# Will this change to a Trainium2 kernel pass its check?

The kernel runs 3 model parts in a row (llama1b, internvit, internlm) on the 8 cores of one Trainium2 chip. It is written with Tile and Bass and kept as a source tree under src/, which a build step joins into one file. The check builds it, runs it in the instruction-level simulator with the race detector on, and compares the outputs with a reference. The source before the change passes.

## The change

~~~diff
--- a/src/common/collect.py
+++ b/src/common/collect.py
@@ -18,17 +18,14 @@
                 arrivals = sum(route(base, r)[0].bit_count() * len(pieces(r)) for r in range(CORES))
                 handle.wait_inc(handle.sems[0], arrivals, acquire=[whole])
 class Collector:
-    def __init__(self, k, name, out):
-        self.k, self.out, self.tiles = k, out, out.shape[0] // 128
-        self.parts = {}
-        self.name = name
-    def send(self, cols, parts):
-        whole = self.k.nc.dram_tensor(f"{self.name}_{cols.start}", [self.out.shape[0], cols.stop - cols.start], BF16)
-        view = whole[:, :].rearrange("(j r i) f -> r j i f", j=self.tiles, r=CORES)
-        to_first(self.k, whole[:, :], lambda rank: [(view[rank, j : j + n], t[row : row + n * RUN, :]) for t, row, j, n in parts])
-        self.parts[cols.start] = whole, cols
-        return whole
-    def store(self, start):
-        nc, (whole, cols) = self.k.nc, self.parts[start]
-        nc.sync.dma_start(out=self.out[:, cols], in_=whole[:, :], cond=nc.sync.partition_id() == 0)
+    def __init__(self, k, name, out, width):
+        self.k, self.out, self.tiles, self.width = k, out, out.shape[0] // 128, width
+        self.whole = [k.nc.dram_tensor(f"{name}_{b}", [out.shape[0], width], BF16) for b in range(out.shape[1] // width)]
+    def send(self, block, parts):
+        whole = self.whole[block][:, :]
+        view = whole.rearrange("(j r i) f -> r j i f", j=self.tiles, r=CORES)
+        to_first(self.k, whole, lambda rank: [(view[rank, j : j + n], t[row : row + n * RUN, :]) for t, row, j, n in parts])
+    def store(self, block):
+        nc, cols = self.k.nc, slice(block * self.width, (block + 1) * self.width)
+        nc.sync.dma_start(out=self.out[:, cols], in_=self.whole[block][:, :], cond=nc.sync.partition_id() == 0)
 
--- a/src/internlm/plan.py
+++ b/src/internlm/plan.py
@@ -1,7 +1,7 @@
 from src.internlm.config import D, HID, KD, KH
 PLAN = [
     ("m.w_gate0", 8 * HID, 2, "l.up1b", "m.up"), ("m.w_up0", 8 * HID, 2, "l.up1b", "m.up"), ("m.w_gate1", 8 * HID, 2, "l.down1", "m.up"),
-    ("m.w_up1", 8 * HID, 2, "l.down1", "m.up"), ("m.w_down", 2 * D * 2, 4, "v.attn", "m.down"),
+    ("m.w_up1", 8 * HID, 2, "l.down1", "m.up"), ("m.w_down", 2 * D * 2, 4, "v.down", "m.down"),
     ("m.h", 2048, 1, "v.up", "v.down"), ("m.junk", 2048, 1, "v.up", "v.down"), ("m.own", 8 * 32, 1, "v.up", "v.down"),
     ("m.all", 8 * 256, 1, "v.up", "v.down"), ("m.hT", KD * 192, 1, "v.down", "m.up"),
     ("m.g", HID * 4, 1, "m.up", "m.up"), ("m.hid", HID * 2, 1, "m.up", "m.up"), ("m.hidT", KH * 192, 1, "m.up", "m.down"),
--- a/src/llama1b/qkv.py
+++ b/src/llama1b/qkv.py
@@ -49,7 +49,7 @@
     yield from [None] * 2
     yield from rope.scaled(k, s, 1)
 def turning(k, s, c, dst, ps, scale, swaps):
-    flat = rope.flat(k, ps[:], scale)
+    flat = rope.flat(k, ps[:], scale, k.nc.scalar if c else k.nc.vector)
     yield
     swapped = swaps.get([P, HALF])
     rope.swap(k, s, flat, swapped[:])
--- a/src/llama1b/rope.py
+++ b/src/llama1b/rope.py
@@ -37,9 +37,12 @@
         s.tables[c].append(arena.get("l.trigR", [P, HALF], F32))
         nc.vector.tensor_tensor(out=s.tables[c][-1][:], in0=flat[:, c * HALF : (c + 1) * HALF], in1=ps[:], op=ALU.mult)
     yield
-def flat(k, src, scale):
+def flat(k, src, scale, engine):
     out = k.arena.get("l.qb", [P, HALF], BF16)
-    k.nc.scalar.mul(out[:], src, scale)
+    if engine is k.nc.scalar:
+        engine.mul(out[:], src, scale)
+    else:
+        engine.tensor_scalar(out=out[:], in0=src, scalar1=scale, scalar2=None, op0=ALU.mult)
     return out
 def swap(k, s, src, ps):
     k.nc.tensor.matmul(ps, lhsT=s.perm[:], rhs=src[:], start=True, stop=True)
--- a/src/schedule.py
+++ b/src/schedule.py
@@ -52,15 +52,16 @@
     k.consts.vectors(k, 3)
     attend.start(k, s)
     with opened(k, [attend.dst(s, 0)]) as x:
-        weave(attend.run(k, s, 0), qkv.run(k, s, 1, 5), 5)
+        rest = qkv.run(k, s, 1, 5)
+        weave_steps(attend.run(k, s, 0), rest, 4, 18)
         attend.send(x, s, 0)
     enter("l.attn1")
     attention = attend.run(k, s, 1)
     with opened(k, oproj.landing(k, s, 0), 4) as x:
-        advance(attention, 5)
-        o = oproj.run(k, s, 0, x, 6)
-        advance(o, 33)
-        weave(attention, o, 1, 0, 5)
+        drain(rest)
+        advance(attention, 3)
+        drain(oproj.run(k, s, 0, x, 6))
+    advance(attention, 3)
     return attention
 def llama_mlp(k, s, v, m, attention):
     enter = k.arena.enter
@@ -93,6 +94,8 @@
     with opened(k, v_norm.landing(k, v, 0), 2) as x:
         down.total(k, s, 0, 0, Banks(k.arena, "total", 6, 2))
         weave(ups, v_norm.run(k, v, 0, s.y[0], "internvit_g_a", "internvit_b_a", 6, x), 0.1)
+    s.out = collect.Collector(k, "y0", k.outs[0], WIDE)
+    s.out.send(0, [(s.y[0], place(0, 0) * 64, 0, 3)])
     enter("l.up1b")
     m_weights.up(k, m, 0)
     up.section(k, s, 1, range(4, 8), Banks(k.arena, "gu", 0, 6), 3)
@@ -112,8 +115,6 @@
     for half in range(2):
         with opened(k, down.landing(k, s, half, 1), 2) as x:
             down.send(x, s, half, 1)
-    s.out = collect.Collector(k, "y0", k.outs[0])
-    s.out.send(slice(0, WIDE), [(s.y[0], place(h, 0) * 64, 3 * h, 3) for h in range(2)])
     drain(v_qkv.run(k, v, 0, banks))
     k.warm.run(7, 6)
     enter("v.qkv")
@@ -123,7 +124,6 @@
     enter, x0 = k.arena.enter, s.y[0]
     enter("v.attn")
     v_weights.rows(k, v, "v.rows_m", ("b_down", "ls_m"))
-    m_weights.down(k, m)
     v_attend.start(k, v)
     v_oproj.start(k, v)
     attention = v_attend.run(k, v)
@@ -158,23 +158,25 @@
         v_down.total(k, v, [1], sums)
         weave(ups, m_norm.rows(k, m, v.y[:32, :], 6, x), 0.2)
     enter("v.down")
-    s.out.send(slice(WIDE, 2 * WIDE), [(s.y[1], place(h, 1) * 64, 3 * h, 3) for h in range(2)])
-    for start in (0, WIDE):
-        s.out.store(start)
+    m_weights.down(k, m)
+    s.out.send(0, [(s.y[0], place(1, 0) * 64, 3, 3)])
+    s.out.send(1, [(s.y[1], place(h, 1) * 64, 3 * h, 3) for h in range(2)])
+    for block in range(2):
+        s.out.store(block)
     with opened(k, [v.recv[:, 1:5, :]]) as x:
         v_down.section(k, v, [2, 3, 4, 5], banks)
         v_down.send(x, v, [2, 3, 4, 5])
     m_norm.gain(k, m)
 def finish(k, v, m):
-    y1, sums, cols = collect.Collector(k, "y1", k.outs[1]), Banks(k.arena, "sum", 4, 2), slice(0, 1024)
+    y1, sums = collect.Collector(k, "y1", k.outs[1], 1024), Banks(k.arena, "sum", 4, 2)
     k.arena.enter("m.up")
     ups = m_up.run(k, m)
     advance(ups, 32)
     v_down.total(k, v, [2], sums)
     v_down.total(k, v, [3, 4, 5], sums)
-    whole = y1.send(cols, [(v.y, 16, 0, 2), (v.y, 64, 2, 3)])
+    y1.send(0, [(v.y, 16, 0, 2), (v.y, 64, 2, 3)])
     y1.store(0)
-    m_down.residual(k, m, whole)
+    m_down.residual(k, m, y1.whole[0])
     drain(ups)
     k.arena.enter("m.down")
     m_down.run(k, m)
~~~

## Review

The diff reorders the llama attention and output projection in src/schedule.py, splits the y0 collection and moves the m.w_down load. This look asks which calls surround the first of those hunks, where weave, weave_steps, advance, drain and opened come from, and what llama_mlp does with the attention generator that is returned.

~~~text
$ cat -n src/schedule.py | sed -n '1,80p'
1	from contextlib import ExitStack
2	from types import SimpleNamespace
3	from concourse import mybir
4	from src.common import collect, consts
5	from src.common.arena import Arena, Banks
6	from src.common.base import BF16, P
7	from src.common.exchange import opened
8	from src.common.pipeline import Pipelines
9	from src.common.stream import Stream
10	from src.common.warm import Warmer
11	from src.common.order import advance, drain, weave, weave_steps
12	from src.internlm import down as m_down
13	from src.internlm import norm as m_norm
14	from src.internlm import plan as m_plan
15	from src.internlm import up as m_up
16	from src.internlm import weights as m_weights
17	from src.internvit import attend as v_attend
18	from src.internvit import down as v_down
19	from src.internvit import norm as v_norm
20	from src.internvit import oproj as v_oproj
21	from src.internvit import plan as v_plan
22	from src.internvit import qkv as v_qkv
23	from src.internvit import up as v_up
24	from src.internvit import weights as v_weights
25	from src.internvit.config import KH, N
26	from src.llama1b import attend, down, load, oproj, plan, qkv, rope, up, weights
27	from src.llama1b.config import WIDE, place
28	ORDER = "load l.qkv l.attn0 l.attn1 l.up0 l.up0b l.down0 l.up1 l.up1b l.down1 v.qkv v.attn v.oproj v.up v.down m.up m.down end".split()
29	IN_ORDER = {mybir.EngineType.PE, mybir.EngineType.Activation, mybir.EngineType.DVE, mybir.EngineType.Pool, mybir.EngineType.SP}
30	def llama_attention(k, s):
31	    enter, s.hA, s.hid, s.x1, s.recv, s.send = k.arena.enter, [], [], [], {}, {}
32	    k.warm = Warmer(k)
33	    load.fetch(k, s)
34	    weights.qkv(k, s)
35	    load.fetch_rest(k, s)
36	    s.w_gate, s.w_up = [], []
37	    weights.o(k, s)
38	    rope.fetch(k, s)
39	    k.warm.run(7, 10)
40	    k.consts = consts.Consts(k)
41	    k.consts.fetch_vectors(k)
42	    load.start(k, s)
43	    load.factors(k, s, 0)
44	    drain(load.run(k, s, 0, Banks(k.arena, "flip", 0, 5)))
45	    load.factors(k, s, 1)
46	    enter("l.qkv")
47	    qkv.start(k, s)
48	    weave(qkv.run(k, s, 0, 0), load.run(k, s, 1, Banks(k.arena, "flip", 3, 2)), 0.25, 24)
49	    enter("l.attn0")
50	    weights.up(k, s, 0)
51	    oproj.residual(k, s)
52	    k.consts.vectors(k, 3)
53	    attend.start(k, s)
54	    with opened(k, [attend.dst(s, 0)]) as x:
55	        weave(attend.run(k, s, 0), qkv.run(k, s, 1, 5), 5)
56	        attend.send(x, s, 0)
57	    enter("l.attn1")
58	    attention = attend.run(k, s, 1)
59	    with opened(k, oproj.landing(k, s, 0), 4) as x:
60	        advance(attention, 5)
61	        o = oproj.run(k, s, 0, x, 6)
62	        advance(o, 33)
63	        weave(attention, o, 1, 0, 5)
64	    return attention
65	def llama_mlp(k, s, v, m, attention):
66	    enter = k.arena.enter
67	    enter("l.up0")
68	    up.start(k, s, 0)
69	    ups = up.run(k, s, 0, range(8), Banks(k.arena, "gu", 4, 4), 2)
70	    with opened(k, [attend.dst(s, 1)]) as x:
71	        weave_steps(ups, attention, 0.1, 52)
72	        k.stream.after = s.last_up
73	        weights.up(k, s, 1)
74	        k.stream.after = None
75	        weave(ups, attention, 0.1, 0, 40)
76	        attend.send(x, s, 1)
77	    enter("l.up0b")
78	    with opened(k, oproj.landing(k, s, 1), 4) as x:
79	        advance(ups, 64)
80	        weave(ups, oproj.run(k, s, 1, x, 0), 0.6, 0, 70)
~~~

The lines show attention advanced inside l.attn1 and carried into l.up0 at lines 71 and 75, but no definitions of weave or advance; those come from src.common.order. Following attend.run of line 58: which banks does it take?

~~~text
$ cat -n src/llama1b/attend.py | sed -n '1,70p'
1	from src.common import owners
2	from src.common.attention import Attention
3	from src.common.base import BF16, CORES, P
4	from src.llama1b.config import HALF, HEADS, TILES
5	def start(k, s):
6	    nc, arena = k.nc, k.arena
7	    s.mixT = [arena.get("l.mixT", [P, CORES, 2, owners.OWN], BF16) for _ in range(2)]
8	    s.mixO = [arena.get("l.mixO", [P, 2 * HALF + owners.RUN], BF16) for _ in range(2)]
9	    for mix in s.mixO:
10	        nc.gpsimd.memset(mix[:, 2 * HALF :], 0.0)
11	def run(k, s, half):
12	    nc = k.nc
13	    def put(i, ps):
14	        j = i % 3 * owners.RUN
15	        for a in range(2):
16	            nc.scalar.copy(s.mixT[half][:, :, a, j : j + owners.RUN], ps[:, a, :].rearrange("p (r i) -> p r i", i=owners.RUN))
17	    banks = ((0, 1), (2, 3), (4,)) if half == 0 else ((0, 4), (2,), (3,))
18	    q = lambda h, i: s.q[half][:, h // 2, i % 3 * P : (i % 3 + 1) * P]
19	    return Attention(k, "l", HEADS, TILES, q, lambda h, a, b: s.k[:, h % 2, a:b], lambda h, j: s.v[:, j, :], put, True, lambda i: banks, 8 if half else 10**6).run(range(3 * half, 3 * half + 3))
20	def dst(s, half):
21	    return s.mixO[half][:, : 2 * HALF].rearrange("p (r m) -> p r m", r=CORES)
22	def send(x, s, half):
23	    x.scatter((dst(s, half), s.mixT[half][:].rearrange("p s a m -> p s (a m)"), "R p S m -> S p R m"))
~~~

The order helpers are imported at line 11 of src/schedule.py from src.common.order. This look asks how weave, weave_steps, advance and drain count steps, so that the new interleaving of attention and qkv can be counted.

~~~text
$ cat -n src/common/order.py | sed -n '1,60p'
1	from concourse import mybir
2	def behind(tc, later, earlier):
3	    info = mybir.DependencyInfo(mybir.DependencyClass.Sync, mybir.DependencyReason.DATA)
4	    bare = lambda x: x if isinstance(x, mybir.Instruction) else x.ins
5	    tc.add_manual_dep(bare(later), bare(earlier).name, info, reason="order by hand")
6	def drain(*stages):
7	    for stage in stages:
8	        for _ in stage:
9	            pass
10	def advance(stage, steps):
11	    for _ in range(steps):
12	        next(stage, None)
13	def weave_steps(main, side, rate, steps):
14	    due = 0.0
15	    for _ in range(steps):
16	        next(main, None)
17	        due += rate
18	        while due >= 1:
19	            due -= 1
20	            next(side, None)
21	def weave(main, side, rate, skip=0, steps=10**6):
22	    due = 0.0
23	    for n in range(steps):
24	        if next(main, main) is main:
25	            break
26	        due += rate if n >= skip else 0
27	        while due >= 1:
28	            due -= 1
29	            next(side, None)
30	    drain(side)
~~~

Line 19 of attend.py builds Attention from src.common.attention with banks (0,1),(2,3),(4,) or (0,4),(2,),(3,), and weave_steps stops after a fixed number of steps without draining either generator. How many steps does Attention.run give for three tiles, and does it end within 18?

~~~text
$ cat -n src/common/attention.py | sed -n '1,80p'
1	from src.common.base import ACT, ALU, BF16, F32, P, X, blocks
2	from src.common.flip import flip
3	class Attention:
4	    def __init__(self, k, prefix, heads, tiles, q, key, v, put, causal, banks, single=10**6):
5	        self.kit, self.prefix, self.heads, self.tiles, self.q, self.k, self.v, self.put, self.causal, self.banks = k, prefix, heads, tiles, q, key, v, put, causal, banks
6	        self.single = single
7	    def bank(self, item, which, shape, dtype=F32):
8	        of = self.banks(item["i"])[which] if which else self.banks(item["i"])[0][: 1 if item["n"] >= self.single else None]
9	        return self.kit.arena.bank(of[item["n"] % len(of)], shape, dtype, ("s", "pT", "av")[which])
10	    def keys(self, i):
11	        return (i + 1) * P if self.causal else self.tiles * P
12	    def score(self, item):
13	        kit, i, h = self.kit, item["i"], item["h"]
14	        nc, mm, c, q, keys = kit.nc, kit.nc.tensor.matmul, kit.consts, self.q(h, i), self.keys(i)
15	        s, full = self.bank(item, 0, [P, -(-keys // 512) * 512]), keys - P if self.causal else keys
16	        for a, n in blocks(full, 512):
17	            mm(s[:, a : a + n], lhsT=q, rhs=self.k(h, a, a + n), start=True, stop=True)
18	        if self.causal:
19	            mm(s[:, full:keys], lhsT=q, rhs=self.k(h, full, keys), start=True, stop=False)
20	            mm(s[:, full:keys], lhsT=c.ident[:], rhs=c.mask[:], start=False, stop=True)
21	        top, total = item["stat"][:, 0, h : h + 1], item["stat"][:, 1, h : h + 1]
22	        nc.vector.tensor_reduce(out=top, in_=s[:, :keys], op=ALU.max, axis=X, negate=True)
23	        item["p"] = kit.arena.get(self.prefix + ".p", [P, keys], BF16)
24	        nc.scalar.activation(out=item["p"][:], in_=s[:, :keys], func=ACT.Exp, bias=top, accum_out=total)
25	    def turn(self, item):
26	        kit, keys = self.kit, self.keys(item["i"])
27	        ps = self.bank(item, 1, [P, keys], BF16)
28	        for a, _ in blocks(keys, P):
29	            flip(kit, ps[:, a : a + P], item["p"][:, a : a + P])
30	        item["pT"] = kit.arena.get(self.prefix + ".pT", [P, keys], BF16)
31	        (kit.nc.scalar.copy if item["n"] % 5 in (1, 4) else kit.nc.vector.tensor_copy)(item["pT"][:], ps[:])
32	    def product(self, item):
33	        h, n = item["h"], self.keys(item["i"]) // P
34	        for j in range(n):
35	            self.kit.nc.tensor.matmul(item["av"][:, h * 64 : h * 64 + 64], lhsT=item["pT"][:, j * P : (j + 1) * P], rhs=self.v(h, j), start=j == 0, stop=j == n - 1)
36	    def divide(self, item):
37	        kit, n, stat = self.kit, self.heads, item["stat"]
38	        kit.nc.vector.reciprocal(stat[:, 1, :n], stat[:, 1, :n])
39	        item["mix"] = kit.arena.get(self.prefix + ".mix", [P, n, 64], BF16)
40	        av = item["av"][:].rearrange("p (h e) -> p h e", h=n)
41	        kit.nc.vector.tensor_tensor(out=item["mix"][:], in0=av, in1=stat[:, 1, :n].unsqueeze(2).to_broadcast([P, n, 64]), op=ALU.mult)
42	    def finish(self, item, then):
43	        ps = self.bank(dict(i=then, n=item["n"]), 1, [P, self.heads // 2, P], BF16)
44	        for a in range(self.heads // 2):
45	            flip(self.kit, ps[:, a, :], item["mix"][:, 2 * a : 2 * a + 2, :].rearrange("p h e -> p (h e)"))
46	        self.put(item["i"], ps)
47	    def run(self, tiles):
48	        todo, items = [(i, h) for i in tiles for h in range(self.heads)], []
49	        last = lambda n: 0 <= n < len(todo) and todo[n][1] == self.heads - 1
50	        for n in range(len(todo) + 6):
51	            if last(n - 5):
52	                self.finish(items[n - 5], todo[min(n, len(todo) - 1)][0])
53	            if n < len(todo):
54	                i, h = todo[n]
55	                if h == 0:
56	                    shared = dict(stat=self.kit.arena.get(self.prefix + ".stat", [P, 2, 4], F32), av=self.bank(dict(i=i, n=i), 2, [P, self.heads * 64]))
57	                items.append(dict(i=i, h=h, n=n, **shared))
58	                self.score(items[n])
59	            yield
60	            if 2 <= n < len(todo) + 2:
61	                self.turn(items[n - 2])
62	            if 3 <= n < len(todo) + 3:
63	                self.product(items[n - 3])
64	            if last(n - 3):
65	                self.divide(items[n - 3])
~~~

Run yields len(todo)+6 times per lines 50 and 59; line 8 restricts scores to the first bank only for n of at least single (8 in half 1), so items below 8 alternate banks 0 and 4, while line 69 of schedule.py gives ups banks from 4. HEADS is not yet read. From kit.arena.bank and get: how are banks, slots and plan phases enforced?

~~~text
$ cat -n src/common/arena.py | sed -n '1,80p'
1	from random import Random
2	from src.common.base import F32, size_of
3	LIMIT = 207 * 1024
4	ALIGN = 64
5	BANK = 2048
6	def up(n):
7	    return -(-n // ALIGN) * ALIGN
8	def fit(rows, at):
9	    placed, where, out = [], {}, []
10	    for row in rows:
11	        name, size, copies, first, last = row
12	        total, a, b = up(size) * copies, at[first], at[last]
13	        offset = 0
14	        for lo, hi in sorted((o, o + n) for o, n, c, d in placed if not (d < a or b < c)):
15	            if offset + total <= lo:
16	                break
17	            offset = max(offset, hi)
18	        placed.append((offset, total, a, b))
19	        where[name] = (offset, up(size), copies)
20	        if offset + total > LIMIT:
21	            out.append(row)
22	    return where, out
23	def pack(rows, order):
24	    at, dice = {stage: i for i, stage in enumerate(order)}, Random(1)
25	    rows = sorted(rows, key=lambda r: -up(r[1]) * r[2])
26	    for _ in range(3000):
27	        where, out = fit(rows, at)
28	        if not out:
29	            return where
30	        row = dice.choice(out)
31	        n = rows.index(row)
32	        rows.insert(dice.randrange(max(n, 1)), rows.pop(n))
33	    live = {s: sum(up(r[1]) * r[2] for r in rows if at[r[3]] <= at[s] <= at[r[4]]) for s in order}
34	    raise AssertionError(f"the buffers do not fit; bytes live in each stage: {live}")
35	class Arena:
36	    def __init__(self, tc, stack, rows, order):
37	        self.where, self.order, self.now = pack(rows, order), order, 0
38	        self.life = {name: (order.index(first), order.index(last)) for name, _, _, first, last in rows}
39	        self.sbuf = stack.enter_context(tc.sbuf_pool(name="arena", bufs=1))
40	        self.psum = stack.enter_context(tc.psum_pool(name="banks", bufs=1))
41	        self.turn = {}
42	    def enter(self, stage):
43	        self.now = self.order.index(stage)
44	    def get(self, name, shape, dtype):
45	        first, last = self.life[name]
46	        assert first <= self.now <= last, f"{name} in stage {self.order[self.now]}"
47	        offset, size, copies = self.where[name]
48	        n = self.turn[name] = self.turn.get(name, -1) + 1
49	        free = size_of(dtype)
50	        for d in shape[1:]:
51	            free *= d
52	        assert free <= size, f"{name}: {free} > {size} bytes"
53	        return self.sbuf.tile(list(shape), dtype, offset=offset + n % copies * size, name=name.replace(".", "_"))
54	    def bank(self, first, shape, dtype=F32, name="bank"):
55	        return self.psum.tile(list(shape), dtype, offset=first * BANK, name=name)
56	class Banks:
57	    def __init__(self, arena, name, first, count, width=1):
58	        self.arena, self.name, self.width = arena, name, width
59	        self.starts, self.n = list(range(first, first + count, width)), 0
60	    def get(self, shape, dtype=F32):
61	        start = self.starts[self.n % len(self.starts)]
62	        self.n += 1
63	        return self.arena.bank(start, shape, dtype, self.name)
~~~

Arena.get asserts at line 46 that the current stage lies within the life in the plan, and bank at line 55 only places a tile at a fixed offset. Hazards: lives of the qkv tiles in l.attn1 after the late drain(rest); attention bank 4 against ups banks 4 to 7; the order of m.w_down. Which lives do llama tiles such as l.qb have?

~~~text
$ cat -n src/llama1b/plan.py | sed -n '1,50p'
1	from src.llama1b.config import COLS, D, HALF, HID, KD, KH, T, TILES, WIDE
2	PLAN = [
3	    ("l.w_q", KD * COLS * 2, 1, "load", "l.attn0"), ("l.w_k", KD * 128, 1, "load", "l.qkv"), ("l.w_kk", KD * 256, 1, "l.qkv", "l.attn0"), ("l.w_v", KD * 128, 1, "load", "l.attn0"),
4	    ("l.w_o", 2 * D * 2, 8, "load", "l.up0b"), ("l.w_gate0", 8 * HID, 2, "l.attn0", "l.up1"), ("l.w_up0", 8 * HID, 2, "l.attn0", "l.up1"),
5	    ("l.w_gate1", 8 * HID, 2, "l.up0", "l.up1b"), ("l.w_up1", 8 * HID, 2, "l.up0", "l.up1b"),
6	    ("l.w_down", 2 * D * 2, 4, "l.down0", "l.down1"),
7	    ("l.x", D * 2, 3, "load", "load"), ("l.x1h", D * 2, 3, "load", "l.qkv"), ("l.junk", D * 2, 1, "load", "l.attn0"), ("l.g_raw", 32, 1, "load", "load"), ("l.g_a", 64, 1, "load", "l.qkv"), ("l.r", 64, 1, "load", "l.attn0"),
8	    ("l.xT0", KD * HALF * 2, 1, "load", "l.qkv"), ("l.xT1", KD * HALF * 2, 1, "load", "l.attn0"), ("l.diag", 512, 3, "load", "l.attn0"),
9	    ("l.trig", TILES * 64, 2, "load", "l.qkv"), ("l.trig4", TILES * 256, 2, "load", "l.qkv"), ("l.trigT", T * 2, 2, "load", "l.attn0"), ("l.trigR", HALF * 4, 4, "load", "l.attn0"),
10	    ("l.qb", HALF * 2, 2, "l.qkv", "l.attn0"), ("l.rot", HALF * 4, 2, "l.qkv", "l.attn0"),
11	    ("l.q", 2 * HALF * 2, 2, "l.qkv", "l.up0"), ("l.k", T * 4, 1, "l.qkv", "l.up0"), ("l.v", TILES * 128, 1, "l.qkv", "l.up0"),
12	    ("l.p", T * 2, 4, "l.attn0", "l.up0"), ("l.pT", T * 2, 3, "l.attn0", "l.up0"), ("l.stat", 32, 4, "l.attn0", "l.up0"), ("l.mix", 512, 2, "l.attn0", "l.up0"),
13	    ("l.mixT", 2 * HALF * 2, 2, "l.attn0", "l.up0"), ("l.mixO", 2 * (2 * HALF + 16), 2, "l.attn0", "l.up0b"), ("l.res", WIDE * 2, 2, "l.attn0", "l.up0b"),
14	    ("l.x1", WIDE * 4, 2, "l.attn1", "v.oproj"), ("l.g_m", WIDE * 2, 2, "l.attn0", "l.up0b"), ("l.h", WIDE * 2, 1, "l.attn1", "l.up0b"), ("l.hT", KD * 48 * 2, 2, "l.attn1", "l.up0b"),
15	    ("l.sq", WIDE, 1, "l.attn1", "l.up0b"), ("l.hA0", 4 * HALF * 2, 4, "l.attn1", "l.down0"), ("l.hA1", 4 * HALF * 2, 4, "l.up0b", "l.up1b"),
16	    ("l.g", HALF * 4, 4, "l.up0", "l.up1b"), ("l.hid0", KH * HALF * 2, 1, "l.up0", "l.down1"), ("l.hid1", KH * HALF * 2, 1, "l.up1", "l.down1"),
17	    ("l.send", 3 * WIDE, 4, "l.down0", "v.qkv"), ("l.recv", 3 * WIDE, 4, "l.down0", "v.oproj"), ("l.y0", WIDE * 2, 1, "l.up1", "end"), ("l.y1", WIDE * 2, 1, "v.oproj", "end"),
18	]
~~~

The plan ends l.qb, l.rot, l.w_q, l.w_kk, l.w_v, l.xT1, l.trigR and l.trigT at l.attn0, so any step left for drain(rest) in l.attn1 that gets one of them decides. How many steps does qkv.run of half 1 have, against 18 times 4, and what do the last ones get and read?

~~~text
$ cat -n src/llama1b/qkv.py | sed -n '1,80p'
1	from src.common.arena import Banks
2	from src.common.base import ACT, BF16, P
3	from src.common.matmul import links
4	from src.llama1b import load, rope
5	from src.llama1b.config import HALF, KD, T, TILES
6	def start(k, s):
7	    arena = k.arena
8	    s.q = [arena.get("l.q", [P, 2, HALF], BF16) for _ in range(2)]
9	    s.k, s.v = arena.get("l.k", [P, 2, T], BF16), arena.get("l.v", [P, TILES, 64], BF16)
10	    for h in range(2):
11	        k.nc.gpsimd.memset(s.k[64 - 64 * h : 128 - 64 * h, h, :], 0.0)
12	    s.w_kk = arena.get("l.w_kk", [P, KD, 2, 64], BF16)
13	    k.nc.vector.tensor_copy(s.w_kk[:], s.w_k[:].unsqueeze(2).to_broadcast([P, KD, 2, 64]))
14	def run(k, s, c, banks):
15	    nc, acc, swaps = k.nc, Banks(k.arena, "qkv", banks, 2), Banks(k.arena, "swap", banks + 2, 1)
16	    heads = [slice(0, 64), slice(64, P)]
17	    parts = [([(rows, s.k[rows, h, c * HALF : (c + 1) * HALF]) for h, rows in enumerate(heads)], lambda f: s.w_kk[:, f].rearrange("p a e -> p (a e)"), 1.0)]
18	    parts += [([(slice(0, P), s.q[c][:, a, :])], lambda f, a=a: s.w_q[:, f, a * P : (a + 1) * P], 0.125) for a in range(2)]
19	    extra, turn = prepare(k, s, c), iter(())
20	    for dst, w, scale in parts:
21	        ps = acc.get([P, HALF])
22	        for f in range(KD):
23	            nc.tensor.matmul(ps[:], lhsT=w(f), rhs=s.xT[c][:, f, :], start=f == 0, stop=f == KD - 1)
24	            if f % 3 == 1:
25	                next(extra, None)
26	            if f in (6, 9):
27	                next(turn, None)
28	            yield
29	        turn = turning(k, s, c, dst, ps, scale, swaps)
30	        next(turn)
31	    for i in range(3):
32	        t, ps = 3 * c + i, acc.get([P, 64])
33	        for n, _ in enumerate(links(k, ps[:], ((s.xT[c][:, f, i * P : (i + 1) * P], s.w_v[:, f, :]) for f in range(KD)))):
34	            if n % 3 == 1:
35	                next(extra, None)
36	            if n in (8, 14):
37	                next(turn, None)
38	            yield
39	        nc.scalar.activation(out=s.v[:, t, :], in_=ps[:], func=ACT.Copy, scale=s.r[:, 1, t : t + 1])
40	def prepare(k, s, c):
41	    if c == 1:
42	        return
43	    yield from rope.prepare(k, s)
44	    load.roots(k, s, 0)
45	    yield
46	    yield from rope.scaled(k, s, 0)
47	    yield from [None] * 6
48	    load.roots(k, s, 1)
49	    yield from [None] * 2
50	    yield from rope.scaled(k, s, 1)
51	def turning(k, s, c, dst, ps, scale, swaps):
52	    flat = rope.flat(k, ps[:], scale)
53	    yield
54	    swapped = swaps.get([P, HALF])
55	    rope.swap(k, s, flat, swapped[:])
56	    yield
57	    rope.turn(k, s.tables[c], dst, flat, swapped[:])
58	    yield
~~~

Lines 20 to 38 give three parts of KD yields, then three v tiles, whose matmuls read s.xT[c] and s.w_v; the swaps and turns lie before the second v tile if links yields KD times. KD is not read yet. From schedule.py line 59: which tiles does oproj.landing get in l.attn1 before drain(rest)?

~~~text
$ cat -n src/llama1b/oproj.py | sed -n '1,75p'
1	from concourse import bass
2	from src.common import norms, owners
3	from src.common.base import ALU, BF16, CORES, F32, P
4	from src.common.flip import flip
5	from src.common.matmul import chain
6	from src.llama1b.config import D, EPS, KD, PARTS, TILES, WIDE, place
7	def residual(k, s):
8	    nc, arena = k.nc, k.arena
9	    s.res = [arena.get("l.res", [P, WIDE], BF16) for _ in range(2)]
10	    s.g_m = [arena.get("l.g_m", [P, WIDE], BF16) for _ in range(2)]
11	    rank = nc.gpsimd.partition_id()
12	    x = owners.token_rows(k.ins["llama1b_x"], TILES)
13	    for half in range(2):
14	        nc.gpsimd.memset(s.res[half][:], 0.0)
15	        for b in range(2):
16	            row, cols = place(half, b) * owners.FOLD, slice(b * WIDE, (b + 1) * WIDE)
17	            src = x[bass.ds(rank, 1), half * 3 : half * 3 + 3, :, cols].rearrange("r j i f -> (r j) i f")
18	            nc.gpsimd.dma_start(out=s.res[half][row : row + owners.OWN, :], in_=src)
19	            nc.gpsimd.dma_start(out=s.g_m[half][row : row + owners.FOLD, :], in_=k.ins["llama1b_g_m"][cols].partition_broadcast(owners.FOLD))
20	def run(k, s, half, x, banks):
21	    nc, arena = k.nc, k.arena
22	    ps, mix = arena.bank(banks, [P, WIDE], name="o"), s.mixO[half]
23	    x1, ss, small = arena.get("l.x1", [P, WIDE], F32), norms.small(k), norms.small(k)
24	    s.x1.append(x1)
25	    for n in range(2):
26	        cols = slice(n * 512, (n + 1) * 512)
27	        for f in range(KD):
28	            for b in range(2):
29	                at = place(half, b) * owners.FOLD
30	                chain(k, ps[at : at + owners.FOLD, cols], [(mix[:, f * owners.OWN : f * owners.OWN + owners.FOLD], s.w_o[f][:, b * WIDE + n * 512 : b * WIDE + (n + 1) * 512])], f == 0, f == KD - 1, at)
31	            yield
32	        nc.vector.tensor_tensor(out=x1[:, cols], in0=ps[:, cols], in1=s.res[half][:, cols], op=ALU.add)
33	        norms.squares(k, ss[:, n : n + 1], x1[:, cols], arena.get("l.sq", [P, 512], BF16)[:])
34	    yield
35	    both = arena.bank(banks, [P, 2], name="pair")
36	    nc.tensor.matmul(both[:], lhsT=k.consts.pair[:], rhs=ss[:, 0:2], start=True, stop=True)
37	    norms.total(k, small[:, 0:1], both[:])
38	    norms.inverse_root(k, small[:, 1:2], small[:, 0:1], D, EPS)
39	    yield
40	    h = arena.get("l.h", [P, WIDE], BF16)
41	    for n in range(2):
42	        cols = slice(n * 512, (n + 1) * 512)
43	        nc.vector.scalar_tensor_tensor(out=h[:, cols], in0=x1[:, cols], scalar=small[:, 1:2], in1=s.g_m[half][:, cols], op0=ALU.mult, op1=ALU.mult)
44	    yield
45	    yield from send(k, s, half, x, h, banks + 1)
46	def send(k, s, half, x, h, bank):
47	    nc, arena = k.nc, k.arena
48	    flips, hT, hA = arena.bank(bank, [P, 8, P], BF16, "hT"), arena.get("l.hT", [P, KD, owners.OWN], BF16), s.hA[half]
49	    for f in range(8):
50	        flip(k, flips[:, f, :], h[:, f * P : (f + 1) * P])
51	    yield
52	    for n, part in enumerate(PARTS):
53	        at, f = place(half, part.start // 8) * owners.FOLD, part.start % 8
54	        (nc.scalar.copy if n % 2 else nc.vector.tensor_copy)(hT[:, part, :], flips[:, f : f + 4, at : at + owners.OWN])
55	        x.gather((hA[n][:].rearrange("p r k m -> p r (k m)"), hT[:, part, :].rearrange("p k m -> p (k m)"), "R p c -> S p R c"))
56	def landing(k, s, half):
57	    s.hA.append([k.arena.get(f"l.hA{half}", [P, CORES, 4, owners.OWN], BF16) for _ in PARTS])
58	    return [t[:] for t in s.hA[half]]
~~~

oproj.landing gets four l.hA0 tiles at line 57 before drain(rest), whose v tiles read l.xT1 and l.w_v: their placement is open. The other hazard is sharper: six advances score items 0 to 5, so item 7 takes bank 4 inside ups. Which lines of up.py decide when a gu bank is taken, filled and read?

~~~text
$ grep -rnE . src/llama1b/up.py
1:from src.common import owners, pipeline
2:from src.common.base import ACT, ALU, BF16, F32, P
3:from src.llama1b.config import HALF, KH, PARTS
4:def start(k, s, half):
5:    s.hid.append(k.arena.get(f"l.hid{half}", [P, KH, HALF], BF16))
6:def chain(s, half, w, m, parts):
7:    w = w[m // 4]
8:    return [(w[f][:, m % 4 * P : (m % 4 + 1) * P], s.hA[half][p][:, :, f % 4, :]) for p in parts for f in range(PARTS[p].start, PARTS[p].stop)]
9:def run(k, s, half, ms, banks, together):
10:    for first in range(ms[0], ms[-1] + 1, together):
11:        todo = [(m, [banks.get([P, HALF]) for _ in range(2)]) for m in range(first, min(first + together, ms[-1] + 1))]
12:        for parts in ([[p] for p in range(4)] if first == 0 else [range(4)]):
13:            for m, tiles in todo:
14:                for ps, w in zip(tiles, (s.w_gate, s.w_up)):
15:                    for n, (lhsT, rhs) in enumerate(chain(s, half, w, m, parts)):
16:                        s.last_up = k.nc.tensor.matmul(ps[:], lhsT=lhsT, rhs=rhs, start=parts[0] + n == 0, stop=parts[-1] == 3 and n == 4 * len(parts) - 1)
17:                        yield
18:                if parts[-1] == 3:
19:                    temps = [k.arena.get("l.g", [P, HALF], F32) for _ in range(2)]
20:                    for _, step in steps(k, s.hid[half], m, temps):
21:                        step(tiles)
22:def steps(k, hid, m, temps):
23:    nc, (t, g) = k.nc, temps
24:    owner = lambda x: x[:].rearrange("p (r j i) -> p r j i", j=3, i=owners.RUN)
25:    return [
26:        (nc.scalar, lambda ps: nc.scalar.activation(out=t[:], in_=ps[0][:], func=ACT.Tanh, scale=0.5)),
27:        (nc.vector, lambda ps: nc.vector.scalar_tensor_tensor(out=g[:], in0=t[:], scalar=1.0, in1=ps[0][:], op0=ALU.add, op1=ALU.mult)),
28:        (nc.vector, lambda ps: nc.vector.tensor_tensor(out=owners.owner_view(hid[:, m, :], 3), in0=owner(g), in1=owner(ps[1]), op=ALU.mult)),
29:    ]
30:def section(k, s, half, ms, banks, depth):
31:    temps = [[k.arena.get("l.g", [P, HALF], F32) for _ in range(2)] for _ in range(2)]
32:    jobs = []
33:    for n, m in enumerate(ms):
34:        chains = [chain(s, half, w, m, range(4)) for w in (s.w_gate, s.w_up)]
35:        jobs.append(pipeline.Job(chains, steps(k, s.hid[half], m, temps[n % 2]), [s.hid[half], *temps[n % 2]]))
36:    reads = s.hA[half] + [t for w in (s.w_gate, s.w_up) for i in sorted({m // 4 for m in ms}) for t in w[i].pieces]
37:    pipeline.run(k, f"up{half}", jobs, banks, HALF, reads, depth=depth, temps=2)
~~~

Line 12 splits the first group in four parts, so the m 0 gate tile in bank 4 is filled in ups steps 1-4, 17-20, 33-36 and 49-52 and read afterwards; item 7 comes between, near step 21. What does Tile do with a tile at an offset whose bytes an older tile with later uses still occupies: wait for its release, or overwrite?

~~~text
$ grep -rnE 'overlap|released|release the|deadlock|offset=' docs
(library or docs, not printed)
~~~

The grep pointed to docs/trainium-docs/programming-models/02-tile.md lines 48 to 65 on offset tiles: overlap is allowed, and the later tile's first write gets waits. What do lines 44 to 80 say for a tile used again after another took its bytes?

~~~text
$ cat -n docs/trainium-docs/programming-models/02-tile.md | sed -n '44,80p'
(library or docs, not printed)
~~~

The page says a tile's first write waits for the last use of tiles written earlier on its bytes, so item 7's score in bank 4 would wait for the reads of the m 0 gate tile. Whether PE may reorder is open. Where is IN_ORDER of schedule.py line 29 used, and what are HEADS and KD?

~~~text
$ grep -rnE 'IN_ORDER|manual_schedule|HEADS\b.* = |^HEADS|^KD|^D\b|^PARTS|^WIDE|, KD.* = |def links|in_order' src
src/internvit/config.py:3:D = 1024
src/internvit/config.py:8:KD = D // 128
src/internvit/config.py:9:HEADS = 2
src/schedule.py:29:IN_ORDER = {mybir.EngineType.PE, mybir.EngineType.Activation, mybir.EngineType.DVE, mybir.EngineType.Pool, mybir.EngineType.SP}
src/schedule.py:185:        stack.enter_context(tc.manual_schedule(engines=IN_ORDER))
src/internlm/config.py:4:KD = D // 128
src/common/matmul.py:1:def links(k, ps, pairs, start=True, stop=True, at=None):
src/llama1b/config.py:5:KD = D // 128
src/llama1b/config.py:6:HEADS = 4
src/llama1b/config.py:11:WIDE = 1024
src/llama1b/config.py:12:PARTS = [slice(f, f + 4) for f in range(0, KD, 4)]
~~~

Line 185 of schedule.py uses manual_schedule with IN_ORDER, which holds PE, and llama HEADS is 4; D is unprinted, so KD stays open. Half 1 attention has 12 items; six advances leave item 7 for l.up0, on bank 4. Still open: the bytes of l.hA0 against l.xT1 and l.w_v, and the y0 and m.w_down moves.

## Verdict

1. The change gives half 1 attention six steps in l.attn1 (two advances of 3) instead of ten (5, then weave's 5). By attention.py 50-59, items 0-5 are scored there, formerly items 0-9.
2. attend.py 17-19 with attention.py 8 puts odd items below 8 in bank 4. Formerly item 7 was scored before ups began; items from 8 use bank 0. Now item 7 falls to weave_steps (schedule.py 71), near ups step 21.
3. ups takes banks 4-7 (schedule.py 69; up.py 11). Its m 0 gate tile lies in bank 4. up.py 12-17 fills it in steps 1-4, 17-20, 33-36 and 49-52, and reads it only afterwards.
4. Tile makes item 7's first write wait for that tile's last use. That use needs matmuls of steps 33-52, which stand behind item 7's score on PE, likely held in program order by manual_schedule (schedule.py 185). This weighs most: a cycle of waits.
5. Half 0 attention has 12 + 6 = 18 yields, so weave_steps with 18 finishes it. That hazard is closed.
6. Open: drain(rest) likely leaves v-tile matmuls reading l.xT1 and l.w_v after oproj.landing gets l.hA0 (oproj.py 57). Placement was not worked out.
7. Open: collector split and m.w_down move, judged less weighty.

Forecast: deadlock.

## The check

~~~text
tile_stack_llama1b_internvit_internlm.py: 41 modules, 1306 lines
E   concourse.bass_interp.DeadlockException: Deadlock detected!
E   Tile s_1246 (needed by I-1247, InstMatmult from src/common/attention.py:17) is waiting for a slot of tag 'offset=8192 bytes=4096 bufs=1 align_bytes=32' of pool 'banks' (bufs=1); live tiles on the bytes of that tag's free slots: gu_1188, gu_1189.
E   If tiles on the same bytes must be live at the same time, give one of them other bytes, for example with offset= or a larger ring window.
Core 0 deadlocked waiting for tile slot s_1246 (space=PSUM, bytes=524288, tag=Some("offset=8192 bytes=4096 bufs=1 align_bytes=32_banks_98")) in I-1247
(cores stuck: [0]; every core's waits and its program are in check.log)
1 failed
~~~

## Finding the cause

The output confirms a cycle at the build: a score tile of 4096 bytes at offset 8192 waits while gu_1188 and gu_1189 live there. This patch asks whether keeping every half 1 score taken beside ups in bank 0 cures it. The placement of l.hA0, the collector split and the m.w_down move remain open and may show in the same run.

The message names score tile s_1246 at offset 8192, which is bank 4 times 2048 bytes, and 4096 bytes long, so banks 4 and 5, held by gu_1188 and gu_1189. The change advances half 1 attention by 3 and 3 in l.attn1, formerly by 5 and 5, so items 0 to 5 are scored there. attend.py line 19 still passes 8 as single, which fits ten steps: below 8, odd items take bank 4. Item 7 is now scored in l.up0, near ups step 21, when the m 0 gate and up tiles in banks 4 and 5 are partly summed (up.py 12-17). Its first write waits for their last use, and that use stands behind it. The two calls advance(attention, 3) in schedule.py set it off.

~~~diff
--- a/src/llama1b/attend.py
+++ b/src/llama1b/attend.py
@@ -16,7 +16,7 @@
             nc.scalar.copy(s.mixT[half][:, :, a, j : j + owners.RUN], ps[:, a, :].rearrange("p (r i) -> p r i", i=owners.RUN))
     banks = ((0, 1), (2, 3), (4,)) if half == 0 else ((0, 4), (2,), (3,))
     q = lambda h, i: s.q[half][:, h // 2, i % 3 * P : (i % 3 + 1) * P]
-    return Attention(k, "l", HEADS, TILES, q, lambda h, a, b: s.k[:, h % 2, a:b], lambda h, j: s.v[:, j, :], put, True, lambda i: banks, 8 if half else 10**6).run(range(3 * half, 3 * half + 3))
+    return Attention(k, "l", HEADS, TILES, q, lambda h, a, b: s.k[:, h % 2, a:b], lambda h, j: s.v[:, j, :], put, True, lambda i: banks, 6 if half else 10**6).run(range(3 * half, 3 * half + 3))
 def dst(s, half):
     return s.mixO[half][:, : 2 * HALF].rearrange("p (r m) -> p r m", r=CORES)
 def send(x, s, half):
~~~

Items 6 to 11 of half 1 all take their score tile at bank 0, so no score tile meets the gu tiles in banks 4 and 5, and the build should get past this cycle. The check likely passes; the placement of l.hA0 over l.xT1 or l.w_v and the two other moves were not worked out and could still fail it.

~~~text
tile_stack_llama1b_internvit_internlm.py: 41 modules, 1306 lines
Relative error of output 0 in the simulator: 4.107e-03
Relative error of output 1 in the simulator: 5.164e-03
Relative error of output 2 in the simulator: 6.535e-03
1 passed
~~~

## Why

The change takes six steps of the half 1 attention in l.attn1 instead of ten, so item 7 is scored in l.up0. With the limit of 8 in src/llama1b/attend.py its score tile took banks 4 and 5, where gu_1188 and gu_1189 were live. Its first write had to wait for their last use, which needs matmuls written later, and Tile's scheduler stopped the build with a deadlock. The message names s_1246 but no item; item 7 follows from counting steps. With only the limit altered, to 6, the check passed, which bears this out. In these runs, the build failed when an odd item below the limit was left to be scored beside ups, and held when the limit did not exceed the steps taken in l.attn1.

Read before the verdict: src/schedule.py:1-80, src/llama1b/attend.py:1-70, src/common/order.py:1-60, src/common/attention.py:1-80, src/common/arena.py:1-80, src/llama1b/plan.py:1-50, src/llama1b/qkv.py:1-80, src/llama1b/oproj.py:1-75, docs/trainium-docs/programming-models/02-tile.md:44-80.
